# Will this change to a Trainium2 kernel pass its check?

The kernel runs 3 model parts in a row (whispd, granmoe, helium) on the 8 cores of one Trainium2 chip. It is written with Tile and Bass and kept as a source tree under src/, which a build step joins into one file. The check builds it, runs it in the instruction-level simulator with the race detector on, and compares the outputs with a reference. The source before the change passes.

## The change

~~~diff
--- a/src/common/context.py
+++ b/src/common/context.py
@@ -13,9 +13,9 @@
             self._sems[name] = self.tc.alloc_semaphore(name, fresh=True)
         return self._sems[name]
     def locate(self):
-        pe, act = self.pe.partition_id(), self.act.partition_id()
+        pe = self.pe.partition_id()
         self.at = SimpleNamespace(
-            act_rows=self.act.snap(act // 4 * 96),
+            pe_rows=self.pe.snap(pe // 4 * 96),
             pe_half=self.pe.snap(pe // 4 * 768),
             pe_mask=self.pe.snap(96 - pe // 4 * 96),
             pe_column=self.pe.snap(pe % 4 * 256),
--- a/src/schedule.py
+++ b/src/schedule.py
@@ -41,40 +41,34 @@
     wait(k, k.pe, ("consts.pool", 1), ("consts.dve", 2))
     norms.statistics(k, index)
     norms.normalize(k)
-    cross_kv.turned(k, 0, index)
-    cross_kv.lifted(k, 0)
     norms.first_gains(k)
     qkv.seed(k)
     biases.keys(k)
     norms.turn_in(k)
     qkv.queries(k, index)
     qkv.keys(k, index)
-    cross_kv.product_keys(k, 0, index)
-    cross_kv.product_values(k, 0, index)
-    cross_kv.values_copied(k, 0)
-    cross_kv.turned(k, 1, index)
-    cross_kv.lifted(k, 1)
+    cross_kv.turned(k, 0, index)
+    cross_kv.lifted(k, 0)
     self_attn.scores(k)
-    cross_kv.keys_copied(k, 0)
     self_attn.maxima(k)
     consts.below_keys(k, 0, 3)
     qkv.values(k, index)
     self_attn.rows(k)
     biases.values(k)
     self_attn.shift(k)
-    cross_kv.product_keys(k, 1, index)
+    cross_kv.product_keys(k, 0, index)
     self_attn.mix(k)
-    cross_kv.turned(k, 2, index)
-    cross_kv.lifted(k, 2)
-    cross_kv.product_values(k, 1, index)
-    cross_kv.values_copied(k, 1)
+    cross_kv.keys_copied(k, 0)
+    cross_kv.turned(k, 1, index)
+    cross_kv.lifted(k, 1)
+    cross_kv.product_values(k, 0, index)
+    cross_kv.values_copied(k, 0)
     self_attn.turned(k)
-    cross_kv.keys_copied(k, 1)
     out_proj.gather(k, "heads", t.mix_t, t.mix_all, ("self.dve", 7))
     source_tiles(k, index)
     out_proj.project(k, "heads", index, "wo", 2, t.mix_all)
 def source_tiles(k, index):
-    for i in range(2, 5):
+    for i in range(1, 5):
         cross_kv.turned(k, i + 1, index)
         cross_kv.lifted(k, i + 1)
         cross_kv.product_keys(k, i, index)
@@ -101,7 +95,7 @@
     cross_kv.piece(k, 1)
     cross_q.emit(k, index)
     wait(k, k.pe, ("kv.keys", 10))
-    warm.spin(k, 8, bank=5)
+    warm.spin(k, 8, bank=6)
     cross_attn.emit(k, lambda: out_proj.seed_bias(k))
     cross_attn.finish(k)
     out_proj.gather(k, "heads2", t.mix_t2, t.mix_all2, ("cross.mix_t", 1))
--- a/src/whispd/biases.py
+++ b/src/whispd/biases.py
@@ -14,8 +14,8 @@
     for some, heads in ((slice(0, E), slice(0, 3, 2)), (slice(E, 2 * E), slice(1, 2))):
         dve.tensor_copy(out=t.k_bias[some, :, heads], in_=by_head[some, :, heads]).then_inc(k.sem("bias.dve"), 1)
 def values(k):
-    t, bank = k.t, k.ps[6]
-    wait(k, k.pe, ("vec.values", 48), ("bias.dve", 2))
+    t, bank = k.t, k.ps[1]
+    wait(k, k.pe, ("vec.values", 48))
     for n, first in enumerate((B_CV, B_V)):
         last = row(k.pe, bank[:, 192 * n : 192 * n + 192], t.ones[0:1, 0:128], t.rows[0:1, first : first + 192], opens=n == 0)
     last.then_inc(k.sem("bias.pe"), 1)
--- a/src/whispd/cross_attn.py
+++ b/src/whispd/cross_attn.py
@@ -59,7 +59,7 @@
         if n == 1:
             beside()
         if 1 < n < 6:
-            warm.spin(k, 4, bank=5)
+            warm.spin(k, 4, bank=6)
     max_row(k, 0)
     row_copy(k, 0)
     shifted(k, 0, 0)
--- a/src/whispd/cross_kv.py
+++ b/src/whispd/cross_kv.py
@@ -8,6 +8,7 @@
 from src.whispd.qkv import pair_and_third
 OWN = 6
 PIECES = ((0, 4), (4, 6))
+KEYS = (6, 5)
 VALUES = (3, 2, 3, 2, 3, 7)
 def values(t, i):
     return t.values_c[:, i, 0 : HEADS * WIDE].rearrange("p (h e) -> p h e", h=HEADS)
@@ -21,11 +22,10 @@
     wait(k, k.act, ("kv.turned", i + 1), ("kv.pv", max(i - 1, 0)))
     k.act.copy(out=t.mem_t[:, i % 2], in_=k.pb[7][:, 0:768].rearrange("p (c r) -> p c r", c=6)).then_inc(k.sem("kv.mem_t"), 1)
 def product_keys(k, i, index):
-    t, ps, mem_t = k.t, k.ps[5 + i % 2], k.t.mem_t[:, i % 2]
+    t, ps, mem_t = k.t, k.ps[KEYS[i % 2]], k.t.mem_t[:, i % 2]
     if i == 0:
         need(k, k.pe, index, "wck.0")
-    if i == 1:
-        wait(k, k.pe, ("bias.dve", 3))
+        wait(k, k.pe, ("bias.dve", 2))
     wait(k, k.pe, ("kv.keys", max(2 * i - 2, 0)), ("kv.mem_t", i + 1))
     for n, (out, cols) in enumerate(pair_and_third(ps, 128)):
         last = chain(k.pe, out, [(t.wck[:, c, cols], mem_t[:, c, :]) for c in range(6)], opens=n == 0)
@@ -38,7 +38,7 @@
     chain(k.pe, k.ps[VALUES[i]][:, 0:192], [(mem_t[:, c, :], t.wcv[:, c, :]) for c in range(6)], opens=True).then_inc(k.sem("kv.pv"), 1)
 def keys_copied(k, i):
     wait(k, k.dve, ("kv.pk", i + 1), ("bias.dve", 2))
-    biases.keys_out(k, k.t.keys_c[0:E, i], k.ps[5 + i % 2], 0, 128, k.sem("kv.keys"))
+    biases.keys_out(k, k.t.keys_c[0:E, i], k.ps[KEYS[i % 2]], 0, 128, k.sem("kv.keys"))
 def values_copied(k, i):
     wait(k, k.act, ("kv.pv", i + 1))
     by_head = k.ps[VALUES[i]][:, 0:192].rearrange("r (h e) -> r h e", h=HEADS)
--- a/src/whispd/loads.py
+++ b/src/whispd/loads.py
@@ -27,12 +27,12 @@
     mem = [Load(f"mem.{a}", k.t.mem[:, a:b, :], mem[:, a:b, :]) for a, b in ((0, 1), (1, 3), (3, 6))]
     return [
         Load("x", k.t.x[:], k.ins["whispd_x"].rearrange("(p r) d -> r p d", p=2)),
+        *_rows(k, "wq", "w_q"),
+        *_rows(k, "wk", "w_k"),
+        *_rows(k, "wv", "w_v"),
         mem[0],
         *_rows(k, "wck", "w_ck"),
         *_rows(k, "wcv", "w_cv"),
-        *_rows(k, "wq", "w_q"),
-        *_rows(k, "wk", "w_k"),
-        *_rows(k, "wv", "w_v"),
         *mem[1:],
         *_rows(k, "wo", "w_o", 2),
         *_rows(k, "wcq", "w_cq"),
--- a/src/whispd/out_proj.py
+++ b/src/whispd/out_proj.py
@@ -7,7 +7,7 @@
 HALVES = ((0, 0, 512), (1, 512, 768))
 def seed_x(k, index):
     need(k, k.pe, index, "x")
-    wait(k, k.pe, ("vec.values", 48))
+    wait(k, k.pe, ("vec.values", 48), ("bias.dve", 3))
     x = k.t.x[:].rearrange("q p d -> q (p d)")
     for bank, lo, hi in HALVES:
         out = k.ps[bank][0:ROWS, 0 : hi - lo]
--- a/src/whispd/qkv.py
+++ b/src/whispd/qkv.py
@@ -1,6 +1,7 @@
 from src.common.kinds import ds
 from src.common.matmul import chain, row
 from src.common.order import wait
+from src.common.prenorm import ORDER, ready
 from src.common.stream import need
 from src.whispd import biases
 from src.whispd.config import B_Q, E, ROWS
@@ -8,31 +9,32 @@
     return ((bank[:, 0:n], slice(0, 2 * E)), (bank[0:E, n : 2 * n], slice(2 * E, 3 * E)))
 def seed(k):
     wait(k, k.pe, ("vec.keys", 48))
-    for i, (out, cols) in enumerate(pair_and_third(k.ps[4], 192)):
-        row(k.pe, out, k.t.rows[0:1, B_Q + cols.start : B_Q + cols.stop], k.t.ones[0:1, 0:192], opens=i == 0)
-def _products(k, index, bank, name, opens):
-    t, pe = k.t, k.pe
-    need(k, pe, index, name + ".0")
-    for i, (out, cols) in enumerate(pair_and_third(k.ps[bank], 192)):
-        last = chain(pe, out, [(getattr(t, name)[:, c, cols], t.h_t[:, c, :]) for c in range(6)], opens=opens and i == 0)
-    last.then_inc(k.sem("qkv.pe"), 1)
+    for i, (out, cols) in enumerate(pair_and_third(k.ps[4], ROWS)):
+        row(k.pe, out, k.t.rows[0:1, B_Q + cols.start : B_Q + cols.stop], k.t.ones[0:1, 0:ROWS], opens=i == 0)
 def queries(k, index):
     t, act, bank = k.t, k.sem("qkv.act"), k.ps[4]
-    wait(k, k.pe, ("ln_a.lo", 3), ("ln_a.hi", 3))
-    _products(k, index, 4, "wq", False)
+    need(k, k.pe, index, "wq.0")
+    mine = ds(k.at.pe_rows, ROWS)
+    for out, cols in pair_and_third(bank, ROWS):
+        for c in ORDER:
+            if cols.start == 0:
+                ready(k, k.pe, "ln_a", c)
+            last = chain(k.pe, out, [(t.wq[:, c, cols], t.h_t[:, c, mine])])
+    last.then_inc(k.sem("qkv.pe"), 1)
     k.act.wait_ge(k.sem("qkv.pe"), 1)
-    mine = ds(k.at.act_rows, 96)
-    both = bank[0:E, 0:384].rearrange("e (h q) -> e h q", h=2)
-    k.act.copy(out=t.queries[0:E, 0:3:2, :], in_=both[:, :, mine]).then_inc(act, 1)
-    k.act.copy(out=t.queries[0:E, 1, :], in_=bank[E : 2 * E, mine]).then_inc(act, 1)
+    k.act.copy(out=t.queries[0:E, 0:3:2, :], in_=bank[0:E, 0 : 2 * ROWS].rearrange("e (h q) -> e h q", h=2)).then_inc(act, 1)
+    k.act.copy(out=t.queries[0:E, 1, :], in_=bank[E : 2 * E, 0:ROWS]).then_inc(act, 1)
 def keys(k, index):
-    _products(k, index, 2, "wk", True)
+    t, pe = k.t, k.pe
+    need(k, pe, index, "wk.0")
+    for i, (out, cols) in enumerate(pair_and_third(k.ps[2], 2 * ROWS)):
+        last = chain(pe, out, [(t.wk[:, c, cols], t.h_t[:, c, :]) for c in range(6)], opens=i == 0)
+    last.then_inc(k.sem("qkv.pe"), 1)
     wait(k, k.dve, ("qkv.pe", 2), ("bias.dve", 2))
-    biases.keys_out(k, k.t.keys[0:E], k.ps[2], 1, 192, k.sem("qkv.dve"))
+    biases.keys_out(k, t.keys[0:E], k.ps[2], 1, 2 * ROWS, k.sem("qkv.dve"))
 def values(k, index):
     t, pe, bank = k.t, k.pe, k.ps[3]
     need(k, pe, index, "wv.0")
-    wait(k, pe, ("kv.vals", 1))
     for j in range(2):
         last = chain(pe, bank[0:ROWS, j * 192 : j * 192 + 192], [(t.h_t[:, c, j * 96 : j * 96 + 96], t.wv[:, c, :]) for c in range(6)], opens=j == 0)
     last.then_inc(k.sem("qkv.pe"), 1)
--- a/src/whispd/self_attn.py
+++ b/src/whispd/self_attn.py
@@ -26,7 +26,7 @@
 def rows(k):
     t, ps, pe = k.t, k.ps, k.pe
     done = k.sem("self.pe")
-    wait(k, pe, ("kv.keys", 2), ("self.dve", 2))
+    wait(k, pe, ("self.dve", 2))
     for h in range(HEADS):
         last = softmax.max_row(pe, ps[5][E : E + 1, h * 96 : h * 96 + 96], t.neg[:, h : h + 1], t.ident)
     last.then_inc(done, 1)
~~~

## Review

Nothing has been read yet; the change reorders src/schedule.py, moves PSUM banks and drops waits. This call reads src/schedule.py to learn the present order of emission and which functions run around the moved calls.

~~~text
$ cat -n src/schedule.py | sed -n '1,80p'
1	from src.common import consts, exchange, stream, tables, vectors, warm
2	from src.common.order import wait
3	from src.granmoe import combine, experts, fold
4	from src.granmoe import loads as granmoe_loads
5	from src.granmoe import tokens as granmoe_tokens
6	from src.helium import attend, cache, output
7	from src.helium import loads as helium_loads
8	from src.helium import qkv as helium_qkv
9	from src.helium import tokens as helium_tokens
10	from src.whispd import biases, cross_attn, cross_kv, cross_q, handover, loads, mlp, norms, out_proj, qkv, self_attn
11	NORM = 18
12	def emit(k):
13	    early, late = granmoe_loads.weights(k)
14	    every = loads.weights(k) + early + helium_loads.caches(k) + late + helium_loads.weights(k)
15	    index = {load.name: i for i, load in enumerate(every)}
16	    enter(k, every)
17	    whispd(k, index)
18	    granmoe(k, index)
19	    helium(k, index)
20	    settle(k)
21	def enter(k, every):
22	    stream.issue(k, every, 0, 1)
23	    vectors.fetch(k, k.sp, "gain", loads.group(k, "gain"))
24	    stream.issue(k, every, 1)
25	    tables.logs(k)
26	    k.locate()
27	    vectors.fetch(k, k.pool, "keys", loads.group(k, "keys"))
28	    consts.emit(k)
29	    vectors.fetch(k, k.pool, "values", loads.group(k, "values"))
30	    exchange.meet(k)
31	    for name in ("cross", "mlp"):
32	        vectors.fetch(k, k.pool, name, loads.group(k, name))
33	    vectors.fetch(k, k.pool, "granmoe", granmoe_loads.vectors(k))
34	    vectors.fetch(k, k.pool, "helium", helium_loads.vectors(k))
35	def whispd(k, index):
36	    self_attention(k, index)
37	    cross_attention(k, index)
38	    feed_forward(k, index)
39	def self_attention(k, index):
40	    t = k.t
41	    wait(k, k.pe, ("consts.pool", 1), ("consts.dve", 2))
42	    norms.statistics(k, index)
43	    norms.normalize(k)
44	    cross_kv.turned(k, 0, index)
45	    cross_kv.lifted(k, 0)
46	    norms.first_gains(k)
47	    qkv.seed(k)
48	    biases.keys(k)
49	    norms.turn_in(k)
50	    qkv.queries(k, index)
51	    qkv.keys(k, index)
52	    cross_kv.product_keys(k, 0, index)
53	    cross_kv.product_values(k, 0, index)
54	    cross_kv.values_copied(k, 0)
55	    cross_kv.turned(k, 1, index)
56	    cross_kv.lifted(k, 1)
57	    self_attn.scores(k)
58	    cross_kv.keys_copied(k, 0)
59	    self_attn.maxima(k)
60	    consts.below_keys(k, 0, 3)
61	    qkv.values(k, index)
62	    self_attn.rows(k)
63	    biases.values(k)
64	    self_attn.shift(k)
65	    cross_kv.product_keys(k, 1, index)
66	    self_attn.mix(k)
67	    cross_kv.turned(k, 2, index)
68	    cross_kv.lifted(k, 2)
69	    cross_kv.product_values(k, 1, index)
70	    cross_kv.values_copied(k, 1)
71	    self_attn.turned(k)
72	    cross_kv.keys_copied(k, 1)
73	    out_proj.gather(k, "heads", t.mix_t, t.mix_all, ("self.dve", 7))
74	    source_tiles(k, index)
75	    out_proj.project(k, "heads", index, "wo", 2, t.mix_all)
76	def source_tiles(k, index):
77	    for i in range(2, 5):
78	        cross_kv.turned(k, i + 1, index)
79	        cross_kv.lifted(k, i + 1)
80	        cross_kv.product_keys(k, i, index)
~~~

The order of calls in self_attention is at src/schedule.py lines 39 to 75, with keys_copied(0) before maxima today. This call asks what follows in source_tiles and where later calls use PSUM banks.

~~~text
$ cat -n src/schedule.py | sed -n '76,135p'
76	def source_tiles(k, index):
77	    for i in range(2, 5):
78	        cross_kv.turned(k, i + 1, index)
79	        cross_kv.lifted(k, i + 1)
80	        cross_kv.product_keys(k, i, index)
81	        cross_kv.keys_copied(k, i)
82	        cross_kv.product_values(k, i, index)
83	        cross_kv.values_copied(k, i)
84	        if i == 2:
85	            consts.below_keys(k, 3, 7)
86	            out_proj.seed_x(k, index)
87	        if i == 3:
88	            cross_kv.piece(k, 0)
89	            consts.below_keys(k, 7, 12)
90	    norms.other_gains(k)
91	def cross_attention(k, index):
92	    t = k.t
93	    cross_kv.product_keys(k, 5, index)
94	    cross_kv.product_values(k, 5, index)
95	    cross_q.seed(k)
96	    wait(k, k.pe, ("kv.vals", 5))
97	    warm.spin(k, 6, bank=3)
98	    norms.before_cross(k)
99	    cross_kv.keys_copied(k, 5)
100	    cross_kv.values_copied(k, 5)
101	    cross_kv.piece(k, 1)
102	    cross_q.emit(k, index)
103	    wait(k, k.pe, ("kv.keys", 10))
104	    warm.spin(k, 8, bank=5)
105	    cross_attn.emit(k, lambda: out_proj.seed_bias(k))
106	    cross_attn.finish(k)
107	    out_proj.gather(k, "heads2", t.mix_t2, t.mix_all2, ("cross.mix_t", 1))
108	    mlp.seed(k)
109	    warm.spin(k, 36, bank=3)
110	    granmoe_tokens.gain(k)
111	    fold.expert(k, 0, index)
112	    consts.emit_folds(k)
113	    cache.rotation(k)
114	    out_proj.project(k, "heads2", index, "wco", 6, t.mix_all2)
115	def feed_forward(k, index):
116	    warm.spin(k, NORM, bank=3)
117	    norms.before_mlp(k)
118	    tables.gelu(k)
119	    mlp.up(k, index)
120	    mlp.quarter(k)
121	    tables.logs(k)
122	    mlp.down(k, index)
123	    handover.scatter(k)
124	    fold.expert(k, 1, index)
125	    handover.emit(k)
126	def granmoe(k, index):
127	    cache.zeros(k)
128	    exchange.blank_elsewhere(k, k.t.y0_rest, k.t.y1, k.t.y2)
129	    for n in range(3):
130	        cache.keys(k, n, index)
131	    granmoe_tokens.turned(k)
132	    granmoe_tokens.factor(k)
133	    tables.silu(k)
134	    granmoe_tokens.eighth(k)
135	    experts.emit(k, index)
~~~

The order of calls in self_attention is at src/schedule.py lines 39 to 75. This call asks which banks, waits and increments src/whispd/cross_kv.py uses for the source tiles.

~~~text
$ cat -n src/whispd/cross_kv.py | sed -n '1,75p'
1	from src.common import exchange
2	from src.common.matmul import chain
3	from src.common.order import wait
4	from src.common.stream import need
5	from src.common.transpose import turn
6	from src.whispd import biases
7	from src.whispd.config import E, HEADS, WIDE
8	from src.whispd.qkv import pair_and_third
9	OWN = 6
10	PIECES = ((0, 4), (4, 6))
11	VALUES = (3, 2, 3, 2, 3, 7)
12	def values(t, i):
13	    return t.values_c[:, i, 0 : HEADS * WIDE].rearrange("p (h e) -> p h e", h=HEADS)
14	def turned(k, i, index):
15	    t = k.t
16	    need(k, k.pe, index, f"mem.{(0, 1, 1, 3, 3, 3)[i]}")
17	    wait(k, k.pe, ("kv.mem_t", i))
18	    turn(k.pe, [(k.pb[7][:, c * 128 : c * 128 + 128], t.mem[:, i, c:768:6]) for c in range(6)], t.ident).then_inc(k.sem("kv.turned"), 1)
19	def lifted(k, i):
20	    t = k.t
21	    wait(k, k.act, ("kv.turned", i + 1), ("kv.pv", max(i - 1, 0)))
22	    k.act.copy(out=t.mem_t[:, i % 2], in_=k.pb[7][:, 0:768].rearrange("p (c r) -> p c r", c=6)).then_inc(k.sem("kv.mem_t"), 1)
23	def product_keys(k, i, index):
24	    t, ps, mem_t = k.t, k.ps[5 + i % 2], k.t.mem_t[:, i % 2]
25	    if i == 0:
26	        need(k, k.pe, index, "wck.0")
27	    if i == 1:
28	        wait(k, k.pe, ("bias.dve", 3))
29	    wait(k, k.pe, ("kv.keys", max(2 * i - 2, 0)), ("kv.mem_t", i + 1))
30	    for n, (out, cols) in enumerate(pair_and_third(ps, 128)):
31	        last = chain(k.pe, out, [(t.wck[:, c, cols], mem_t[:, c, :]) for c in range(6)], opens=n == 0)
32	    last.then_inc(k.sem("kv.pk"), 1)
33	def product_values(k, i, index):
34	    t, mem_t = k.t, k.t.mem_t[:, i % 2]
35	    if i == 0:
36	        need(k, k.pe, index, "wcv.0")
37	    wait(k, k.pe, ("kv.vals", max(i - 1, 0)))
38	    chain(k.pe, k.ps[VALUES[i]][:, 0:192], [(mem_t[:, c, :], t.wcv[:, c, :]) for c in range(6)], opens=True).then_inc(k.sem("kv.pv"), 1)
39	def keys_copied(k, i):
40	    wait(k, k.dve, ("kv.pk", i + 1), ("bias.dve", 2))
41	    biases.keys_out(k, k.t.keys_c[0:E, i], k.ps[5 + i % 2], 0, 128, k.sem("kv.keys"))
42	def values_copied(k, i):
43	    wait(k, k.act, ("kv.pv", i + 1))
44	    by_head = k.ps[VALUES[i]][:, 0:192].rearrange("r (h e) -> r h e", h=HEADS)
45	    k.act.copy(out=values(k.t, i)[:, :, 0:E], in_=by_head).then_inc(k.sem("kv.vals"), 1)
46	def piece(k, n):
47	    t, (lo, hi) = k.t, PIECES[n]
48	    wait(k, k.pool, ("kv.keys", 2 * hi), ("kv.vals", hi))
49	    flat = lambda ap: ap.rearrange("p i h e -> p (i h e)")
50	    exchange.across_halves(k, f"kv.in{n}", [
51	        (flat(t.keys_c[0:E, OWN + lo : OWN + hi]), flat(t.keys_c[0:E, lo:hi])),
52	        tuple(t.values_c[:, a + lo : a + hi].rearrange("p i w -> p (i w)") for a in (OWN, 0)),
53	    ])
~~~

The order of calls in self_attention is at src/schedule.py lines 39 to 75. This call asks which banks and semaphore counts src/whispd/self_attn.py relies on.

~~~text
$ cat -n src/whispd/self_attn.py | sed -n '1,80p'
1	from src.common import softmax
2	from src.common.kinds import ds
3	from src.common.matmul import chain
4	from src.common.order import wait
5	from src.common.transpose import turn
6	from src.whispd.config import E, HEADS, ROWS, SCALE, WIDE
7	SHIFTED = (4, 2)
8	def scores(k):
9	    t, ps, pe = k.t, k.ps, k.pe
10	    ident = t.ident[0:ROWS, 0:ROWS]
11	    wait(k, pe, ("consts.pool", 3), ("consts.dve", 3), ("qkv.act", 2), ("qkv.dve", 2))
12	    for bank, heads in ((4, (0, 1)), (2, (2,))):
13	        n = len(heads)
14	        wide = t.mask[:, ds(k.at.pe_mask, 192)].rearrange("q (o r) -> q o r", o=1).broadcast_to([ROWS, n, 192])
15	        chain(pe, ps[bank][0:ROWS, 0 : n * 192].rearrange("q (h r) -> q h r", h=n), [(ident, wide)], opens=True)
16	        for i, h in enumerate(heads):
17	            last = chain(pe, ps[bank][0:ROWS, i * 192 : i * 192 + 192], [(t.queries[:, h, :], t.keys[:, h, :])])
18	        last.then_inc(k.sem("self.pe"), 1)
19	def maxima(k):
20	    t, ps = k.t, k.ps
21	    done, dve = k.sem("self.pe"), k.sem("self.dve")
22	    k.dve.wait_ge(done, 1)
23	    softmax.negated_max(k.dve, t.neg[:, 0:2], ps[4][0:ROWS, 0:384].rearrange("q (h r) -> q h r", h=2)).then_inc(dve, 1)
24	    k.dve.wait_ge(done, 2)
25	    softmax.negated_max(k.dve, t.neg[:, 2:3], ps[2][0:ROWS, 0:192]).then_inc(dve, 1)
26	def rows(k):
27	    t, ps, pe = k.t, k.ps, k.pe
28	    done = k.sem("self.pe")
29	    wait(k, pe, ("kv.keys", 2), ("self.dve", 2))
30	    for h in range(HEADS):
31	        last = softmax.max_row(pe, ps[5][E : E + 1, h * 96 : h * 96 + 96], t.neg[:, h : h + 1], t.ident)
32	    last.then_inc(done, 1)
33	    k.act.wait_ge(done, 3)
34	    k.act.copy(out=t.queries[E : E + 1], in_=ps[5][E : E + 1, 0:288].rearrange("e (h q) -> e h q", h=3)).then_inc(k.sem("self.act"), 1)
35	def shift(k):
36	    t, ps, pe = k.t, k.ps, k.pe
37	    done = k.sem("self.pe")
38	    strip = t.mask_t[:].rearrange("r j q -> r (j q)")
39	    for j, bank in enumerate(SHIFTED):
40	        hidden = strip[:, ds(k.at.pe_mask + 96 * j, 96)].rearrange("r (o q) -> r o q", o=1).broadcast_to([ROWS, HEADS, 96])
41	        chain(pe, ps[bank][0:ROWS, 0:288].rearrange("r (h q) -> r h q", h=3), [(t.ident[0:ROWS, 0:ROWS], hidden)], opens=True)
42	    wait(k, pe, ("self.act", 1))
43	    for j, bank in enumerate(SHIFTED):
44	        for h in range(HEADS):
45	            last = chain(pe, ps[bank][0:ROWS, h * 96 : h * 96 + 96], [(t.keys[:, h, j * 96 : j * 96 + 96], t.queries[:, h, :])])
46	        last.then_inc(done, 1)
47	        k.act.wait_ge(done, 4 + j)
48	        softmax.weights(k.act, t.probs[:, j, :], ps[bank][0:ROWS, 0:288], SCALE).then_inc(k.sem("self.act"), 1)
49	def mix(k):
50	    t, ps, pe = k.t, k.ps, k.pe
51	    done = k.sem("self.pe")
52	    wait(k, pe, ("qkv.act", 3))
53	    for j in range(2):
54	        wait(k, pe, ("self.act", 2 + j))
55	        for h in range(HEADS):
56	            last = chain(pe, ps[5][0:ROWS, h * WIDE : h * WIDE + WIDE], [(t.probs[:, j, h * 96 : h * 96 + 96], t.values[:, j, h, :])], opens=j == 0 and h == 0)
57	    last.then_inc(done, 1)
58	    wait(k, k.dve, ("self.pe", 6), ("bias.dve", 3))
59	    mixed = ps[5][0:ROWS, 0 : HEADS * WIDE].rearrange("q (h e) -> q h e", h=HEADS)
60	    softmax.divide(k.dve, t.mixed[:].rearrange("q (h e) -> q h e", h=HEADS), mixed, t.inverse[:], k.sem("self.dve"), 2, t.v_bias[0:ROWS, 1, :])
61	def turned(k):
62	    t, done = k.t, k.sem("self.pe")
63	    wait(k, k.pe, ("self.dve", 6))
64	    turn(k.pe, [(k.pb[4][0:32, j * 96 : j * 96 + 96], t.mixed[:, j:192:6]) for j in range(6)], t.ident).then_inc(done, 1)
65	    k.dve.wait_ge(done, 7)
66	    k.dve.tensor_copy(out=t.mix_t[:], in_=k.pb[4][0:32, 0:576]).then_inc(k.sem("self.dve"), 1)
~~~

The order of calls in self_attention is at src/schedule.py lines 39 to 75. This call asks which banks and counts src/whispd/biases.py uses, since biases.values moves from bank 6 to bank 1.

~~~text
$ cat -n src/whispd/biases.py | sed -n '1,60p'
1	from src.common.kinds import ADD
2	from src.common.matmul import row
3	from src.common.order import wait
4	from src.whispd.config import B_CK, B_CV, B_K, B_V, E
5	def keys(k):
6	    t, dve, bank = k.t, k.dve, k.ps[6]
7	    for n, first in enumerate((B_CK, B_K)):
8	        for h in range(3):
9	            at, column = E if h == 1 else 0, 3 * n + h
10	            last = row(k.pe, bank[at : at + E, column : column + 1], t.rows[0:1, first + h * E : first + h * E + E], t.ones[0:1, 0:1], opens=column < 2)
11	    last.then_inc(k.sem("bias.pe"), 1)
12	    wait(k, dve, ("bias.pe", 1))
13	    by_head = bank[:, 0:6].rearrange("e (n h) -> e n h", n=2)
14	    for some, heads in ((slice(0, E), slice(0, 3, 2)), (slice(E, 2 * E), slice(1, 2))):
15	        dve.tensor_copy(out=t.k_bias[some, :, heads], in_=by_head[some, :, heads]).then_inc(k.sem("bias.dve"), 1)
16	def values(k):
17	    t, bank = k.t, k.ps[6]
18	    wait(k, k.pe, ("vec.values", 48), ("bias.dve", 2))
19	    for n, first in enumerate((B_CV, B_V)):
20	        last = row(k.pe, bank[:, 192 * n : 192 * n + 192], t.ones[0:1, 0:128], t.rows[0:1, first : first + 192], opens=n == 0)
21	    last.then_inc(k.sem("bias.pe"), 1)
22	    wait(k, k.dve, ("bias.pe", 2))
23	    k.dve.tensor_copy(out=t.v_bias[:].rearrange("p n v -> p (n v)"), in_=bank[:, 0:384]).then_inc(k.sem("bias.dve"), 1)
24	def keys_out(k, out, bank, n, width, sem):
25	    t, dve = k.t, k.dve
26	    both = bank[0:E, 0 : 2 * width].rearrange("e (h r) -> e h r", h=2)
27	    wide = t.k_bias[0:E, n, 0:3:2].rearrange("e (h o) -> e h o", o=1).broadcast_to([E, 2, width])
28	    dve.tensor_tensor(out=out[:, 0:3:2, :], in0=both, in1=wide, op=ADD).then_inc(sem, 1)
29	    dve.tensor_scalar(out=out[:, 1, :], in0=bank[E : 2 * E, 0:width], scalar1=t.k_bias[E : 2 * E, n, 1:2], scalar2=None, op0=ADD).then_inc(sem, 1)
~~~

The order of calls in self_attention is at src/schedule.py lines 39 to 75. This call asks how src/whispd/qkv.py today guards banks 2, 3 and 4.

~~~text
$ cat -n src/whispd/qkv.py | sed -n '1,60p'
1	from src.common.kinds import ds
2	from src.common.matmul import chain, row
3	from src.common.order import wait
4	from src.common.stream import need
5	from src.whispd import biases
6	from src.whispd.config import B_Q, E, ROWS
7	def pair_and_third(bank, n):
8	    return ((bank[:, 0:n], slice(0, 2 * E)), (bank[0:E, n : 2 * n], slice(2 * E, 3 * E)))
9	def seed(k):
10	    wait(k, k.pe, ("vec.keys", 48))
11	    for i, (out, cols) in enumerate(pair_and_third(k.ps[4], 192)):
12	        row(k.pe, out, k.t.rows[0:1, B_Q + cols.start : B_Q + cols.stop], k.t.ones[0:1, 0:192], opens=i == 0)
13	def _products(k, index, bank, name, opens):
14	    t, pe = k.t, k.pe
15	    need(k, pe, index, name + ".0")
16	    for i, (out, cols) in enumerate(pair_and_third(k.ps[bank], 192)):
17	        last = chain(pe, out, [(getattr(t, name)[:, c, cols], t.h_t[:, c, :]) for c in range(6)], opens=opens and i == 0)
18	    last.then_inc(k.sem("qkv.pe"), 1)
19	def queries(k, index):
20	    t, act, bank = k.t, k.sem("qkv.act"), k.ps[4]
21	    wait(k, k.pe, ("ln_a.lo", 3), ("ln_a.hi", 3))
22	    _products(k, index, 4, "wq", False)
23	    k.act.wait_ge(k.sem("qkv.pe"), 1)
24	    mine = ds(k.at.act_rows, 96)
25	    both = bank[0:E, 0:384].rearrange("e (h q) -> e h q", h=2)
26	    k.act.copy(out=t.queries[0:E, 0:3:2, :], in_=both[:, :, mine]).then_inc(act, 1)
27	    k.act.copy(out=t.queries[0:E, 1, :], in_=bank[E : 2 * E, mine]).then_inc(act, 1)
28	def keys(k, index):
29	    _products(k, index, 2, "wk", True)
30	    wait(k, k.dve, ("qkv.pe", 2), ("bias.dve", 2))
31	    biases.keys_out(k, k.t.keys[0:E], k.ps[2], 1, 192, k.sem("qkv.dve"))
32	def values(k, index):
33	    t, pe, bank = k.t, k.pe, k.ps[3]
34	    need(k, pe, index, "wv.0")
35	    wait(k, pe, ("kv.vals", 1))
36	    for j in range(2):
37	        last = chain(pe, bank[0:ROWS, j * 192 : j * 192 + 192], [(t.h_t[:, c, j * 96 : j * 96 + 96], t.wv[:, c, :]) for c in range(6)], opens=j == 0)
38	    last.then_inc(k.sem("qkv.pe"), 1)
39	    k.act.wait_ge(k.sem("qkv.pe"), 3)
40	    k.act.copy(out=t.values[:, :, :, 0:E], in_=bank[0:ROWS, 0:384].rearrange("r (j h e) -> r j h e", j=2, h=3)).then_inc(k.sem("qkv.act"), 1)
~~~

Hazards: (a) bank 1 in biases.values against norms; (b) bank 5 between divide and product_keys(1); (c) banks 5 and 6 against cross_attn and spins; (d) h_t readiness; (e) load order; (f) pe_rows registers. This call reads cross_attn for (c): which banks does it use?

~~~text
$ cat -n src/whispd/cross_attn.py | sed -n '1,80p'
1	from concourse import mybir
2	from src.common import exchange, softmax, warm
3	from src.common.kinds import FREE
4	from src.common.matmul import chain
5	from src.common.order import wait
6	from src.common.transpose import turn
7	from src.whispd.config import E, HEADS, ROWS, SCALE, TILES, WIDE
8	from src.whispd.cross_kv import values
9	ROUNDS = 3
10	ORDER = ((0, 0), (0, 1), (1, 0), (1, 1), (0, 2), (1, 2), (2, 0), (2, 1), (2, 2))
11	RING = 2
12	SHIFTED = (5, 7)
13	def scores(k, n):
14	    t, (h, j) = k.t, ORDER[n]
15	    bank = k.ps[2 + n % RING]
16	    if n < ORDER.index((0, j)) + 1:
17	        wait(k, k.pe, *(((("cq.act", 2), ("kv.keys", 8), ("consts.below", 12)), (("kv.keys", 12),), ())[j]))
18	        if j:
19	            exchange.landed(k, k.pe, f"kv.in{j - 1}", 2 * exchange.EACH)
20	    if n >= RING:
21	        wait(k, k.pe, ("cross.max", n - RING + 1))
22	    chain(k.pe, bank[0:ROWS, :].rearrange("q (i r) -> q i r", i=4), [(t.queries_c[:, h, :], t.keys_c[:, 4 * j : 4 * j + 4, h, :])], opens=True).then_inc(k.sem("cross.s"), 1)
23	    k.dve.wait_ge(k.sem("cross.s"), n + 1)
24	    at = ROUNDS * h + j
25	    softmax.negated_max(k.dve, t.neg9[:, at : at + 1], bank[0:ROWS, :]).then_inc(k.sem("cross.max"), 1)
26	    if j == ROUNDS - 1:
27	        k.dve.wait_ge(k.sem("cross.max"), n + 1)
28	        k.dve.tensor_reduce(out=t.neg[:, h : h + 1], in_=t.neg9[:, 3 * h : 3 * h + 3], axis=FREE, op=mybir.AluOpType.min).then_inc(k.sem("cross.min"), 1)
29	def max_row(k, h):
30	    t = k.t
31	    wait(k, k.pe, ("cross.min", h + 1), ("cross.row", h))
32	    src = k.ps[4][E : E + 1, h * 96 : h * 96 + 96]
33	    softmax.max_row(k.pe, src, t.neg[:, h : h + 1], t.ident).then_inc(k.sem("cross.r"), 1)
34	def row_copy(k, h):
35	    k.act.wait_ge(k.sem("cross.r"), h + 1)
36	    k.act.copy(out=k.t.queries_c[E : E + 1, h, :], in_=k.ps[4][E : E + 1, h * 96 : h * 96 + 96]).then_inc(k.sem("cross.row"), 1)
37	def shifted(k, h, j):
38	    t, u = k.t, ROUNDS * h + j
39	    bank = k.ps[SHIFTED[u % 2]]
40	    wait(k, k.pe, ("cross.exp", u - 1) if u >= 2 else ("kv.vals", 6))
41	    wait(k, k.pe, ("cross.row", h + 1))
42	    for i in range(4):
43	        last = k.pe.matmul(bank[:, i * 96 : i * 96 + 96], lhsT=t.keys_c[:, 4 * j + i, h, :], rhs=t.queries_c[:, h, :], start=i == 0, stop=True, skip_group_check=True)
44	    last.then_inc(k.sem("cross.st"), 1)
45	    k.act.wait_ge(k.sem("cross.st"), u + 1)
46	    out = t.probs_c[:, h, 4 * j : 4 * j + 4, :]
47	    softmax.weights(k.act, out, bank[:, 0:384].rearrange("r (i q) -> r i q", i=4), SCALE).then_inc(k.sem("cross.exp"), 1)
48	def mix(k, h):
49	    t = k.t
50	    for i in range(TILES):
51	        if i % 4 == 0:
52	            wait(k, k.pe, ("cross.exp", ROUNDS * h + i // 4 + 1))
53	        last = chain(k.pe, k.ps[6][0:ROWS, h * WIDE : h * WIDE + WIDE], [(t.probs_c[:, h, i, :], values(t, i)[:, h, :])], opens=h == 0 and i == 0)
54	    if h == HEADS - 1:
55	        last.then_inc(k.sem("cross.pv"), 1)
56	def emit(k, beside):
57	    for n in range(7):
58	        scores(k, n)
59	        if n == 1:
60	            beside()
61	        if 1 < n < 6:
62	            warm.spin(k, 4, bank=5)
63	    max_row(k, 0)
64	    row_copy(k, 0)
65	    shifted(k, 0, 0)
66	    scores(k, 7)
67	    max_row(k, 1)
68	    row_copy(k, 1)
69	    shifted(k, 0, 1)
70	    scores(k, 8)
71	    shifted(k, 0, 2)
72	    shifted(k, 1, 0)
73	    mix(k, 0)
74	    shifted(k, 1, 1)
75	    shifted(k, 1, 2)
76	    max_row(k, 2)
77	    row_copy(k, 2)
78	    mix(k, 1)
79	    for j in range(ROUNDS):
80	        shifted(k, 2, j)
~~~

Hazards as listed: (a) bank 1 of biases.values against norms, (d) readiness of h_t. This call asks which banks and semaphores src/whispd/norms.py uses before the moved instructions.

~~~text
$ cat -n src/whispd/norms.py | sed -n '1,80p'
1	from src.common import prenorm
2	from src.common.order import wait
3	from src.common.stream import need
4	from src.whispd import config as c
5	from src.whispd.out_proj import residual
6	def _of(k, first):
7	    return k.t.gains[:, first : first + 6]
8	def _tiles(k):
9	    return [[(k.t.x[:, i, lo : lo + 384], lo, []) for lo in (0, 384)] for i in range(2)]
10	def statistics(k, index):
11	    need(k, k.dve, index, "x")
12	    prenorm.statistics(k, "ln_a", _tiles(k))
13	def normalize(k):
14	    prenorm.normalize(k, "ln_a", _tiles(k))
15	def first_gains(k):
16	    t = k.t
17	    k.dve.wait_ge(k.sem("vec.gain"), 32)
18	    k.dve.tensor_copy(out=t.gains[:, 0:12], in_=t.gains_in[:, 0:12]).then_inc(k.sem("gains.dve"), 1)
19	def turn_in(k):
20	    t = k.t
21	    k.dve.wait_ge(k.sem("gains.dve"), 1)
22	    k.act.wait_ge(k.sem("gains.dve"), 1)
23	    ready = [[("ln_a.dve", 8 + 2 * i), ("consts.pool", 1)] for i in range(2)]
24	    prenorm.transposed(k, "ln_a", 2, _of(k, c.GAIN_A), _of(k, c.BIAS_A), 2, t.h_t, ready)
25	def other_gains(k):
26	    wait(k, k.dve, ("vec.cross", 48), ("vec.mlp", 80))
27	    k.dve.tensor_copy(out=k.t.gains[:, 12:36], in_=k.t.gains_in[:, 12:36]).then_inc(k.sem("gains.dve"), 1)
28	    k.dve.wait_ge(k.sem("gains.dve"), 2)
29	    k.act.wait_ge(k.sem("gains.dve"), 2)
30	def before_cross(k):
31	    prenorm.residual(k, "ln_c", residual(k, "heads"), _of(k, c.GAIN_C), _of(k, c.BIAS_C), 2, k.t.h_t[:, :, 0:96])
32	def before_mlp(k):
33	    prenorm.residual(k, "ln_m", residual(k, "heads2"), _of(k, c.GAIN_M), _of(k, c.BIAS_M), 2, k.t.h_t[:, :, 0:96])
~~~

Hazard (d): queries now uses ORDER and ready imported from src/common/prenorm.py. This call asks what these two define and which counts they wait for.

~~~text
$ cat -n src/common/prenorm.py | sed -n '1,80p'
1	from src.common.kinds import ADD, FN, MUL, SUB
2	from src.common.order import wait
3	from src.common.transpose import turn
4	EPS = 1e-5
5	def statistics(k, name, tiles):
6	    t, d = k.t, k.sem(name + ".dve")
7	    for i, tile in enumerate(tiles):
8	        for j, (src, _, waits) in enumerate(tile):
9	            wait(k, k.dve, *waits)
10	            k.dve.bn_stats(out=t.ln_stats[:, i, j, :], in_=src).then_inc(d, 1)
11	        k.dve.wait_ge(d, 3 * i + 2)
12	        k.dve.bn_aggr(out=t.ln_mean[:, i, :], in_=t.ln_stats[:, i].rearrange("p a b -> p (a b)")).then_inc(d, 1)
13	        rstd(k, name, i)
14	def rstd(k, name, i):
15	    t, a = k.t, k.sem(name + ".act")
16	    wait(k, k.act, (name + ".dve", 3 * i + 3))
17	    k.act.activation(out=t.ln_rstd[:, i : i + 1], in_=t.ln_mean[:, i, 1:2], func=FN.Ln, bias=EPS).then_inc(a, 1)
18	    k.act.wait_ge(a, 2 * i + 1)
19	    k.act.activation(out=t.ln_rstd[:, i : i + 1], in_=t.ln_rstd[:, i : i + 1], func=FN.Exp, scale=-0.5).then_inc(a, 1)
20	def normalize(k, name, tiles):
21	    t, d = k.t, k.sem(name + ".dve")
22	    for i, tile in enumerate(tiles):
23	        k.dve.wait_ge(k.sem(name + ".act"), 2 * i + 2)
24	        for src, first, _ in tile:
25	            xn = t.xn[:, i, first : first + src.shape[-1]]
26	            k.dve.tensor_scalar(out=xn, in0=src, scalar1=t.ln_mean[:, i, 0:1], scalar2=t.ln_rstd[:, i : i + 1], op0=SUB, op1=MUL).then_inc(d, 1)
27	def normalize_banks(k, name, tile):
28	    t, d = k.t, k.sem(name + ".dve")
29	    (one, _, _), (two, first, _) = tile
30	    k.dve.wait_ge(k.sem(name + ".act"), 2)
31	    k.dve.scalar_tensor_tensor(out=t.ln_shift[:], in0=t.ln_mean[:, 0, 0:1], scalar=-1.0, in1=t.ln_rstd[:, 0:1], op0=MUL, op1=MUL).then_inc(d, 1)
32	    k.dve.tensor_scalar(out=t.xn[:, 0, 0:first], in0=one, scalar1=t.ln_mean[:, 0, 0:1], scalar2=t.ln_rstd[:, 0:1], op0=SUB, op1=MUL).then_inc(d, 1)
33	    wait(k, k.act, (name + ".dve", 4))
34	    k.act.activation(out=t.xn[:, 0, first:768], in_=two, func=FN.Identity, scale=t.ln_rstd[:, 0:1], bias=t.ln_shift[:, 0:1]).then_inc(k.sem(name + ".act"), 1)
35	def transposed(k, name, m, gain, bias, bank, out, ready_at):
36	    t, rows = k.t, 96 * m
37	    for i in range(m):
38	        wait(k, k.pe, *ready_at[i])
39	        for part in (0, 1):
40	            dst = k.pb[bank + part]
41	            last = turn(k.pe, [(dst[:, c * rows + i * 96 : c * rows + i * 96 + 96], t.xn[:, i, 3 * part + c : 768 : 6]) for c in range(3)], t.ident)
42	            if i == m - 1:
43	                last.then_inc(k.sem(name + ".pe"), 1)
44	    k.dve.wait_ge(k.sem(name + ".pe"), 1)
45	    for c in range(3):
46	        src = k.pb[bank][:, c * rows : (c + 1) * rows]
47	        k.dve.tensor_scalar(out=out[:, c, :], in0=src, scalar1=gain[:, c : c + 1], scalar2=bias[:, c : c + 1], op0=MUL, op1=ADD).then_inc(k.sem(name + ".lo"), 1)
48	    k.act.wait_ge(k.sem(name + ".pe"), 2)
49	    for c in range(3, 6):
50	        src = k.pb[bank + 1][:, (c - 3) * rows : (c - 2) * rows]
51	        k.act.activation(out=out[:, c, :], in_=src, func=FN.Identity, scale=gain[:, c : c + 1], bias=bias[:, c : c + 1]).then_inc(k.sem(name + ".hi"), 1)
52	def residual(k, name, tile, gain, bias, bank, out):
53	    statistics(k, name, [tile])
54	    normalize_banks(k, name, tile)
55	    transposed(k, name, 1, gain, bias, bank, out, [[(name + ".dve", 5), (name + ".act", 3)]])
56	ORDER = (0, 3, 1, 4, 2, 5)
57	def ready(k, engine, name, c):
58	    engine.wait_ge(k.sem(name + (".lo" if c < 3 else ".hi")), c % 3 + 1)
~~~

Hazard (e): the load list is reordered in src/whispd/loads.py. This call asks how src/common/stream.py issues loads and what need waits for.

~~~text
$ cat -n src/common/stream.py | sed -n '1,80p'
1	RING, TRICKLE = 8, 3
2	class Load:
3	    def __init__(self, name, dst, src, after=(), trickle=False):
4	        self.name, self.dst, self.src, self.after, self.trickle = name, dst, src, after, trickle
5	def slot(k, i):
6	    return k.sem(f"stream.{i % RING}")
7	def complete(k, engine, i):
8	    engine.wait_ge(slot(k, i), 16 * (i // RING + 1))
9	def issue(k, loads, first=0, end=None):
10	    for i, load in list(enumerate(loads))[first:end]:
11	        for name, count in load.after:
12	            k.sp.wait_ge(k.sem(name), count)
13	        ahead = i - (TRICKLE if load.trickle else RING)
14	        if ahead >= 0:
15	            complete(k, k.sp, ahead)
16	        if load.trickle and i >= RING:
17	            complete(k, k.sp, i - RING)
18	        k.sp.dma_start(out=load.dst, in_=load.src).then_inc(slot(k, i), 16)
19	def need(k, engine, index, name):
20	    complete(k, engine, index[name])
~~~

Hazard (b) rests on when divide increments self.dve relative to its reads of bank 5. This call asks that of src/common/softmax.py.

~~~text
$ cat -n src/common/softmax.py | sed -n '1,60p'
1	from src.common.kinds import ADD, FN, FREE, MAX, MUL
2	def negated_max(dve, out, scores):
3	    return dve.tensor_reduce(out=out, in_=scores, axis=FREE, op=MAX, negate=True)
4	def max_row(pe, out, negated, ident):
5	    rows = negated.shape[0]
6	    return pe.matmul(out, lhsT=negated, rhs=ident[0:rows, 0:rows], start=True, stop=True, skip_group_check=True)
7	def weights(act, out, shifted, scale):
8	    return act.activation(out=out, in_=shifted, func=FN.Exp, scale=scale)
9	def divide(dve, out, mixed, inverse, sem, at, bias):
10	    rows, heads, wide = mixed.shape
11	    e = wide - 1
12	    dve.reciprocal(out=inverse, in_=mixed[:, :, e]).then_inc(sem, 1)
13	    dve.wait_ge(sem, at + 1)
14	    for h in range(heads):
15	        dve.scalar_tensor_tensor(out=out[:, h, :], in0=mixed[:, h, 0:e], scalar=inverse[:, h : h + 1], in1=bias[:, e * h : e * h + e], op0=MUL, op1=ADD).then_inc(sem, 1)
~~~

Hazard (a) also needs src/whispd/out_proj.py, whose seed_x gains a wait. This call asks which banks it opens and what the gather waits for.

~~~text
$ cat -n src/whispd/out_proj.py | sed -n '1,60p'
1	from src.common import exchange
2	from src.common.kinds import ds
3	from src.common.matmul import chain, row
4	from src.common.order import wait
5	from src.common.stream import need
6	from src.whispd.config import B_CO, B_O, ROWS
7	HALVES = ((0, 0, 512), (1, 512, 768))
8	def seed_x(k, index):
9	    need(k, k.pe, index, "x")
10	    wait(k, k.pe, ("vec.values", 48))
11	    x = k.t.x[:].rearrange("q p d -> q (p d)")
12	    for bank, lo, hi in HALVES:
13	        out = k.ps[bank][0:ROWS, 0 : hi - lo]
14	        chain(k.pe, out, [(k.t.ident[0:ROWS, 0:ROWS], x[:, ds(k.at.pe_half + lo, hi - lo)])], opens=True)
15	        row(k.pe, out, k.t.ones[0:1, 0:96], k.t.rows[0:1, B_O + lo : B_O + hi])
16	def seed_bias(k):
17	    wait(k, k.pe, ("vec.mlp", 80), ("ln_c.dve", 5), ("ln_c.act", 3))
18	    for bank, lo, hi in HALVES:
19	        row(k.pe, k.ps[bank][0:ROWS, 0 : hi - lo], k.t.ones[0:1, 0:96], k.t.rows[0:1, B_CO + lo : B_CO + hi])
20	def gather(k, name, src, out, after):
21	    wait(k, k.pool, after)
22	    exchange.within_half(k, name, lambda g, member: (out[32 * g : 32 * g + 32].rearrange("p j q -> p (j q)"), src[:]))
23	def project(k, name, index, weights, pieces, mixed):
24	    w = getattr(k.t, weights)
25	    for i in range(max(pieces - 3, 0), pieces):
26	        need(k, k.pe, index, f"{weights}.{i}")
27	    exchange.landed(k, k.pe, name, exchange.WITHIN)
28	    for bank, lo, hi in HALVES:
29	        chain(k.pe, k.ps[bank][0:ROWS, 0 : hi - lo], [(mixed[:, j, :], w[:, j, lo:hi]) for j in range(6)]).then_inc(k.sem(name + ".pe"), 1)
30	def residual(k, name):
31	    return [(k.ps[bank][0:ROWS, 0 : hi - lo], lo, [(name + ".pe", bank + 1)]) for bank, lo, hi in HALVES]
~~~

(f) stays partly open: one PE snap is added to three. Does the changed kernel pass?

## Verdict

1. The change delays source tiles 0 and 1, swaps their banks to KEYS = (6, 5), computes the core's own 96 query columns, and moves biases.values to bank 1.
2. Bank 5: rows dropped kv.keys 2, but tile 0 now uses bank 6. product_keys(1) follows self_attn.turned, whose self.dve 6 covers the last divide read (softmax.py 12-15).
3. Bank 6: product_keys(0) waits bias.dve 2, after the k_bias copies. Spins follow kv.keys 10, covering tile 4; tile 5 in bank 5 is covered by kv.keys 12 before shifted.
4. Banks 2 and 3: mix waits qkv.act 3 and self.act 3 before product_values(0) and (1). The transposes' readers finish before keys, since queries waits for all six ready counts. That also covers qkv.values without kv.vals 1.
5. Bank 1: seed_x, the next user read, waits bias.dve 3. The bias.dve 2 dropped from biases.values follows from qkv.dve 2 in scores.
6. mem_t: lifted(2) waits kv.pv 1, lifted(3) waits kv.pv 2.
7. Loads: the list keeps its length, need uses the new index, the reordered loads have no gate.
8. Weightiest: the dynamic PE slice of h_t. seed_x and scores use such slices on PE; offset 0 or 96 plus 96 fits 192. A register limit or conservative overlap check was not read and stays open, likely harmless. No wait cycle appears.

Forecast: passes.

## The check

~~~text
tile_stack_whispd_granmoe_helium.py: 46 modules, 1613 lines
Relative error of output 0 in the simulator: 4.685e-03
Relative error of output 1 in the simulator: 5.063e-03
Relative error of output 2 in the simulator: 6.050e-03
1 passed
~~~

## What the pass rests on

The changed kernel passed with output errors of 4.685e-03, 5.063e-03 and 6.050e-03. The bias.dve waits of product_keys(0) and seed_x are implied by qkv.dve 2 and self.dve 6, so they carry less. Does the kernel fail once queries no longer calls ready for each piece of h_t?

The call of ready in qkv.queries is what orders the PE reads of h_t after the six pieces are written, three by DVE (ln_a.lo) and three by ACT (ln_a.hi), in prenorm.py lines 45 to 51. keys and values carry no wait of their own on these counts. Without it PE goes from the transposes to the query products with nothing but the wq.0 load in between, so it should read h_t before its first bytes are written, and the check that a read finds written bytes, or else the race detector, should stop the run.

~~~diff
--- a/src/whispd/qkv.py
+++ b/src/whispd/qkv.py
@@ -17,8 +17,6 @@
     mine = ds(k.at.pe_rows, ROWS)
     for out, cols in pair_and_third(bank, ROWS):
         for c in ORDER:
-            if cols.start == 0:
-                ready(k, k.pe, "ln_a", c)
             last = chain(k.pe, out, [(t.wq[:, c, cols], t.h_t[:, c, mine])])
     last.then_inc(k.sem("qkv.pe"), 1)
     k.act.wait_ge(k.sem("qkv.pe"), 1)
~~~

The run fails in the simulator on all eight cores with an uninitialized read of h_t by a PE matmul in qkv.queries; less likely, a RaceCondition on h_t. No deadlock and no build refusal.

~~~text
tile_stack_whispd_granmoe_helium.py: 46 modules, 1611 lines
E   concourse.bass_interp.WorkerFailure: Worker process crashed during simulation: 1 (exit code 1), 2 (exit code 1), 3 (exit code 1), 4 (exit code 1), 5 (exit code 1), 6 (exit code 1), 7 (exit code 1), 8 (exit code 1)
E   Worker 1 raised RuntimeError: Attempt to read data for sbuf tensor timed_kernel/h_t_122 (id: 35) accessed memory that's uninitialized [len(self.mem_ids) = 130]
E   caused by RuntimeError: in instruction I-520: OpDebugInfo(OpDebugInfoData { op_name: None, tensorizer_id: None, filename: Some("tile_stack_whispd_granmoe_helium.py"), lineno: Some(225), bass_funcname: Some("common_matmul__chain"), kernel_name: Some("test_tile_stack_whispd_granmoe_helium:timed_kernel"), 
E   (The other workers' errors are in this exception's `raised`, and on stderr.)
1 failed
~~~

## Why

The changed kernel passed, and the broken variant isolates one support of that pass: in src/whispd/qkv.py, queries calls ready for each of the six pieces of h_t, on ln_a.lo (written by DVE) and ln_a.hi (written by ACT), before PE first reads the piece. With those two lines removed, all eight workers crashed, and worker 1 reported an uninitialized read of h_t at an instruction of chain. The runs do not isolate the bank moves; that product_keys(1) reuses bank 5 after self_attn.turned waits self.dve 6 rests on the printed lines alone. To carry away: the kernel held where PE waited in queries for all three counts of both ln_a.lo and ln_a.hi, at once before the change or piece by piece after it, and failed where queries waited on neither.

Read before the verdict: src/schedule.py:1-80, src/schedule.py:76-135, src/whispd/cross_kv.py:1-75, src/whispd/self_attn.py:1-80, src/whispd/biases.py:1-60, src/whispd/qkv.py:1-60, src/whispd/cross_attn.py:1-80, src/whispd/norms.py:1-80, src/common/prenorm.py:1-80, src/common/stream.py:1-80, src/common/softmax.py:1-60, src/whispd/out_proj.py:1-60.
